# Will this change to a Trainium2 kernel pass its check?

The kernel runs 3 model parts in a row (cnx2, whispe, mpt1b) on the 8 cores of one Trainium2 chip. It is written with Tile and Bass and kept as a source tree under src/, which a build step joins into one file. The check builds it, runs it in the instruction-level simulator with the race detector on, and compares the outputs with a reference. The source before the change passes.

## The change

~~~diff
--- a/src/cnx2/conv.py
+++ b/src/cnx2/conv.py
@@ -8,32 +8,34 @@
         cols_ps = b[7][:].bitcast(BF)
         dve.wait(pe.mark(nc.tensor.transpose(cols_ps[:, :72], t["rows1"][:, :], ident[:72, :72])))
         m_cols = dve.mark(nc.vector.tensor_copy(t["cols1"][:, :], cols_ps[:, :72]))
-        m_move = dve.mark(nc.vector.tensor_copy(t["move"][:, :], t["move32"][:, :]))
-        pe.wait(m_move)
+        for lane in (act, pool, dve):
+            lane.wait(m_cols)
+        def diagonals(k):
+            marks = {}
+            for j in range(TAPS):
+                out, tap = t["diag"][:, k * TAPS + j, :], t["cols1"][:, COL_TAPS + j * 8 + k:COL_TAPS + j * 8 + k + 1]
+                if j < 4:
+                    marks[0] = dve.mark(nc.vector.tensor_scalar_mul(out, ident[:], tap))
+                elif j < 6:
+                    marks[1] = act.mark(nc.scalar.activation(out, ident[:], ACT.Copy, scale=tap))
+                else:
+                    marks[2] = pool.mark(nc.gpsimd.tensor_scalar_mul(out, ident[:], tap))
+            return marks.values()
+        m_diag = [diagonals(k) for k in range(2)]
+        pe.wait(dve.mark(nc.vector.tensor_copy(t["move"][:, :], t["move32"][:, :])))
         m_x = []
         for half, bank in ((0, b[0]), (1, b[6])):
-            ps = bank[:].bitcast(BF)
+            ps = bank[:]
             for k in range(4):
                 at = (4 * half + k) * 128
-                m = nc.tensor.transpose(ps[:, k * WINDOW:(k + 1) * WINDOW], t["xw"][:, at:at + 128], t["move"][:, :])
+                m = nc.tensor.matmul(ps[:, k * WINDOW:(k + 1) * WINDOW], t["xw"][:, at:at + 128], t["move"][:, :], start=True, stop=True)
             m = pe.mark(m)
             lane, copy = ((act, nc.scalar.copy), (dve, nc.vector.tensor_copy))[half]
             lane.wait(m)
             m_x.append(lane.mark(copy(xT[half][:].rearrange("p k c -> p (k c)"), ps[:, :4 * WINDOW])))
-        act.wait(m_cols)
-        pool.wait(m_cols)
-        dve.wait(m_cols)
+        m_diag += [diagonals(k) for k in range(2, 8)]
         for k in range(8):
-            marks = [m_x[k // 4]]
-            for j in range(TAPS):
-                out, tap = t["diag"][:, k * TAPS + j, :], t["cols1"][:, COL_TAPS + j * 8 + k:COL_TAPS + j * 8 + k + 1]
-                if j < 4:
-                    m_d = dve.mark(nc.vector.tensor_scalar_mul(out, ident[:], tap))
-                elif j < 6:
-                    m_a = act.mark(nc.scalar.activation(out, ident[:], ACT.Copy, scale=tap))
-                else:
-                    m_p = pool.mark(nc.gpsimd.tensor_scalar_mul(out, ident[:], tap))
-            pe.wait(*marks, m_d, m_a, m_p)
+            pe.wait(m_x[k // 4], *m_diag[k])
             o = b[1 + k // 4][:OWN, (k % 4) * 128:(k % 4 + 1) * 128]
             for j in range(TAPS):
                 m = nc.tensor.matmul(o, xT[k // 4][:, k % 4, j:j + OWN], t["diag"][:, k * TAPS + j, :], start=(j == 0), stop=(j == TAPS - 1))
--- /dev/null
+++ b/src/cnx2/fold.py
@@ -0,0 +1,8 @@
+def fold(g):
+    t, L, nc = g.t, g.lanes, g.nc
+    with L.section("cnx2.fold") as done:
+        for m in range(4):
+            k = L.dve.mark(nc.vector.tensor_mul(t["wdn1"][:, m, :], t["wdn1"][:, m, :], t["ls1"][:]))
+        done(k, t["wdn1"], t["ls1"])
+        done(L.pool.mark(nc.gpsimd.tensor_mul(t["brows"][0:1, :], t["brows"][0:1, :], t["ls1"][0:1, :])), t["brows"], t["ls1"])
+
--- a/src/cnx2/load.py
+++ b/src/cnx2/load.py
@@ -1,8 +1,7 @@
 from concourse import bass
 def window(g):
-    t, pid = g.t, g.pid
-    start = g.nc.s_assert_within(pid * 96 - (pid // 7) * 3 - ((pid + 7) // 8) * 3, 0, 666)
-    return [(t["xw"], [(t["xw"][:, :], g.ins["cnx2_x"][bass.ds(start, 102), :])]),
+    t, pid, x = g.t, g.pid, g.ins["cnx2_x"]
+    return [(t["xw"], [(t["xw"][0:112, :], x[bass.ds(pid * 92, 112), :]), (t["xw"][112:124, :], x[bass.ds(pid * 92 + 112, 12), :])]),
             (t["move32"], [(t["move32"][:, :], g.moves[bass.ds(pid, 1), :, :].rearrange("a i j -> (a i) j"))])]
 def vectors(g):
     t, ins = g.t, g.ins
@@ -11,20 +10,14 @@
         parts.append((t["rows1"][at:at + 8, :], ins[name][:].rearrange("(k c) -> k c", c=128)))
         at += 8
     return [(t["rows1"], parts)]
-def weights(g):
-    t, ins = g.t, g.ins
-    up = ins["cnx2_w_up0"][:, :].rearrange("(k p) n -> p k n", p=128)
-    down = ins["cnx2_w_down0"][:, :].rearrange("(k p) n -> p k n", p=128)
-    return [(t["wup1a"], [(t["wup1a"][:], up[:, 0:4, :])]), (t["wup1b"], [(t["wup1b"][:], up[:, 4:8, :])]), (t["wdn1"], [(t["wdn1"][:], down)])]
+def up_weights(g):
+    t, up = g.t, g.ins["cnx2_w_up0"][:, :].rearrange("(k p) n -> p k n", p=128)
+    return [(t[n], [(t[n][:, k:k + 2, :], up[:, at + k:at + k + 2, :]) for k in (0, 2)]) for n, at in (("wup1a", 0), ("wup1b", 4))]
+def down_weights(g):
+    t, down = g.t, g.ins["cnx2_w_down0"][:, :].rearrange("(k p) n -> p k n", p=128)
+    ls = g.ins["cnx2_ls0"][:].rearrange("(a c) -> a c", a=1).to_broadcast([128, 1024])
+    return [(t["wdn1"], [(t["wdn1"][:, k, :], down[:, k, :]) for k in range(4)]), (t["ls1"], [(t["ls1"][:], ls)])]
 def residual(g):
-    t, x = g.t, g.ins["cnx2_x"]
-    own = x[:, :].rearrange("(t r) c -> t r c", r=128)[:, bass.ds(g.pid * 16, 16), :]
-    ls = g.ins["cnx2_ls0"][:].rearrange("(h c) -> h c", h=2)
-    half = lambda n, h: slice(n * h, n * h + n)
-    col = lambda h: slice(512 * h, 512 * h + 512)
-    groups = []
-    for xr, lsr, rows, ts in (("xr1", "ls1", 64, range(4)), ("xr1B", "ls1B", 32, range(4, 6))):
-        groups.append((t[xr], [(t[xr][rows * h + 16 * (k - ts[0]):rows * h + 16 * (k - ts[0]) + 16, :], own[k, :, col(h)]) for h in range(2) for k in ts]))
-        groups.append((t[lsr], [(t[lsr][half(rows, h), :], ls[h:h + 1, :].to_broadcast([rows, 512])) for h in range(2)]))
-    return groups
+    t, own = g.t, g.ins["cnx2_x"][:, :].rearrange("(t r) c -> t r c", r=128)[:, bass.ds(g.pid * 16, 16), :]
+    return [(t["xr1"], [(t["xr1"][16 * k:16 * k + 16, :], own[k]) for k in range(6)])]
 
--- a/src/cnx2/merge.py
+++ b/src/cnx2/merge.py
@@ -1,19 +1,20 @@
-from src.common.consts import ALU
 def merge(g, rest):
     t, L, nc, b = g.t, g.lanes, g.nc, g.banks
     pe, act, dve, pool = L.all
-    rows, s = (32, "B") if rest else (64, "")
+    rows, at, s, bank = (32, 64, "B", b[7]) if rest else (64, 0, "", b[6])
     arrivals = [(t["yr1c"], k, 4 + k) for k in range(2)] if rest else [(t["yr1" + "ab"[k // 2]], k % 2, k) for k in range(4)]
-    tmp, y, ls, xr, bank = t["t1" + s], t["y0" + s], t["ls1" + s], t["xr1" + s], b[7 if rest else 6]
+    y = t["y0" + s]
     with L.section("cnx2.merge" + s) as done:
-        for h in range(2):
-            out, cols = bank[rows * h:rows * h + rows, :], slice(512 * h, 512 * h + 512)
-            nc.tensor.matmul(out, t["ones"][0:1, :rows], t["brows"][0:1, cols], start=True, stop=False)
-            for n, (yr, k, sel) in enumerate(arrivals):
+        half = [(bank[rows * h:rows * h + rows, :], slice(512 * h, 512 * h + 512)) for h in range(2)]
+        for out, cols in half:
+            nc.tensor.matmul(out, t["ident"][:96, at:at + rows], t["xr1"][:, cols], start=True, stop=False)
+        for out, cols in half:
+            nc.tensor.matmul(out, t["ones"][0:1, :rows], t["brows"][0:1, cols], start=False, stop=False)
+        for n, (yr, k, sel) in enumerate(arrivals):
+            for out, cols in half:
                 mm = nc.tensor.matmul(out, t["sel"][:, sel, :rows], yr[:, k, cols], start=False, stop=(n == len(arrivals) - 1))
         m = pe.mark(mm)
-        done(m, bank, t["ones"], t["brows"], t["sel"], *{id(a): a for a, _, _ in arrivals}.values())
-        dve.wait(m)
-        dve.wait(dve.mark(nc.vector.tensor_tensor(tmp[:], bank[:2 * rows, :], ls[:], ALU.mult)))
-        done(dve.mark(nc.vector.tensor_tensor(y[:], tmp[:], xr[:], ALU.add)), bank, tmp, ls, xr, y)
+        done(m, bank, t["ident"], t["xr1"], t["ones"], t["brows"], t["sel"], *{id(a): a for a, _, _ in arrivals}.values())
+        act.wait(m)
+        done(act.mark(nc.scalar.copy(y[:], bank[:2 * rows, :])), bank, y)
 
--- a/src/cnx2/plan.py
+++ b/src/cnx2/plan.py
@@ -1,17 +1,16 @@
 from src.common.consts import BF, F32
 PLAN = {
     "wup1a": ("wa", 0, [128, 4, 512], BF), "wup1b": ("wa", 4096, [128, 4, 512], BF), "wdn1": ("wa", 8192, [128, 4, 1024], BF),
-    "xw": ("hd", 0, [102, 1024], BF), "hid1": ("hd", 2048, [128, 4, 768], BF),
+    "xw": ("hd", 0, [124, 1024], BF), "hid1": ("hd", 2048, [128, 4, 768], BF),
     "diag": ("d", 0, [128, 56, 128], BF),
     "yp1a": ("d", 0, [128, 2, 1024], BF), "yp1b": ("d", 4096, [128, 2, 1024], BF), "yp1c": ("d", 8192, [128, 2, 1024], BF),
     "h1a": ("h1", 0, [128, 8, 4, 96], BF), "h1b": ("h1", 6144, [128, 8, 4, 96], BF),
     "yr1a": ("yr", 0, [128, 2, 1024], BF), "yr1b": ("yr", 4096, [128, 2, 1024], BF), "yr1c": ("yr", 8192, [128, 2, 1024], BF),
     "xT0": ("s1", 0, [128, 4, 102], BF), "xT1": ("s1", 832, [128, 4, 102], BF), "z1": ("s1", 1664, [96, 1024], BF),
     "hs1a": ("s1", 3712, [128, 4, 96], BF), "hs1b": ("s1", 4480, [128, 4, 96], BF),
-    "t1": ("s1", 1664, [128, 512], F32), "t1B": ("s1", 1664, [64, 512], F32),
-    "xr1": ("s1", 5248, [128, 512], BF), "xr1B": ("s1", 6272, [64, 512], BF),
-    "ls1": ("s1", 7296, [128, 512], BF), "ls1B": ("s1", 8320, [64, 512], BF),
-    "rows1": ("s1", 9344, [72, 128], BF), "move": ("s1", 9600, [102, 102], BF), "move32": ("s1", 11040, [102, 102], F32), "junk1": ("s1", 9856, [128, 384], BF),
+    "xr1": ("s1", 5248, [96, 1024], BF), "ls1": ("s1", 7296, [128, 1024], BF),
+    "rows1": ("s1", 9344, [72, 128], BF), "move": ("s1", 9600, [124, 102], BF), "move32": ("s1", 11040, [124, 102], F32),
+    "junk1": ("s1", 9856, [128, 384], BF),
     "st1": ("s1", 10624, [96, 2, 6], F32), "mv1": ("s1", 10688, [96, 2], F32), "rs1": ("s1", 10720, [96, 1], F32),
     "nm1": ("s1", 10752, [96, 1], F32), "sq1": ("s1", 10784, [128, 8], F32), "size1": ("s1", 10816, [128, 4], F32),
     "part1": ("s1", 10848, [128, 1], F32), "allp1": ("s1", 10880, [128, 8], F32), "tot1": ("s1", 10912, [128, 4], F32),
--- a/src/common/consts.py
+++ b/src/common/consts.py
@@ -10,42 +10,42 @@
     "ident": ("const", 0, [128, 128], BF), "ident32": ("const", 256, [128, 128], F32), "ones": ("const", 768, [128, 128], BF),
     "mean4096": ("const", 1024, [128, 128], F32), "pairs": ("const", 1536, [128, 2, 128], F32),
     "sel": ("const", 2560, [128, 6, 64], BF), "eps": ("const", 3328, [128, 2], F32),     "selrow": ("const", 3392, [128, 2, 128], BF), "ones32": ("const", 3904, [128, 1], F32), "row32": ("const", 6656, [1, 130], F32),
-    "halves": ("const", 7200, [128, 2, 16], BF),
+    "halves": ("const", 7200, [128, 2, 16], BF), "sign": ("const", 7264, [128, 1], F32), "mod16": ("const", 7296, [128, 16], F32),
     "cols1": ("const", 3936, [128, 72], F32), "cols2": ("const", 4224, [128, 48], F32), "cols3": ("const", 4416, [128, 16], F32),
     "bias3": ("const", 4480, [128, 2], F32), "dist3": ("const", 4512, [128, 1], F32), "slope3": ("const", 4544, [128, 2], BF),
     "brows": ("const", 4576, [97, 1024], BF), "power": ("const", 6624, [128, 2], F32),
 }
 def window_table():
-    r, i, j = np.arange(8)[:, None, None], np.arange(102)[None, :, None], np.arange(102)[None, None, :]
-    start = np.where(r == 0, 0, np.where(r == 7, 666, 96 * r - 3))
-    return (start + i == 96 * r - 3 + j).astype(np.float32)
-def pair_table():
-    p = np.arange(128)
-    same = (p[:, None] % 64 == p[None, :] % 64).astype(np.float32)
-    sign = np.where(p[:, None] < 64, 1.0, -1.0).astype(np.float32)
-    return np.stack([0.5 * same, 0.5 * same * sign], 1)
-def sel_table():
-    p, q = np.arange(128)[:, None, None], np.arange(64)[None, None, :]
-    t = np.arange(6)[None, :, None]
-    return ((p % 16 == q % 16) & (q // 16 == np.where(t < 4, t, t - 4))).astype(np.float32)
-def selrow_table():
-    p, q = np.arange(128)[:, None, None], np.arange(128)[None, None, :]
-    h = np.arange(2)[None, :, None]
-    return ((p % 64 == q % 64) & (p // 64 == h)).astype(np.float32)
-def build(nc, t):
+    r, i, j = np.arange(8)[:, None, None], np.arange(124)[None, :, None], np.arange(102)[None, None, :]
+    return (92 * r + i == 96 * r - 3 + j).astype(np.float32)
+def identities(nc, t):
     make_identity(nc, t["ident"][:])
     nc.vector.memset(t["ones"][:], 1.0)
     nc.vector.memset(t["power"][:, 0:1], -0.5)
     nc.vector.memset(t["power"][:, 1:2], 0.5)
-    nc.vector.memset(t["mean4096"][:], 1.0 / 4096)
-    nc.vector.memset(t["ones32"][:], 1.0)
-    nc.vector.memset(t["halves"][:], 0.0)
+def selections(nc, t):
+    v, ident, pairs, sel, selrow = nc.vector, t["ident"], t["pairs"], t["sel"], t["selrow"]
+    v.memset(t["mean4096"][:], 1.0 / 4096)
+    v.memset(t["ones32"][:], 1.0)
+    v.memset(t["halves"][:], 0.0)
     for h in range(2):
-        nc.vector.memset(t["halves"][:, h, 8 * h:8 * h + 8], 1.0)
-    nc.vector.memset(t["row32"][:, 0:128], 1.0)
-    nc.vector.memset(t["row32"][:, 128:129], 0.0)
-    nc.vector.memset(t["row32"][:, 129:130], 1e-5)
-    nc.vector.tensor_copy(t["ident32"][:], t["ident"][:])
-    for name, table in (("pairs", pair_table()), ("sel", sel_table()), ("selrow", selrow_table())):
-        nc.gpsimd.dma_start(out=t[name][:], in_=nc.inline_tensor(table, name=f"{name}_table")[:])
+        v.memset(t["halves"][:, h, 8 * h:8 * h + 8], 1.0)
+    v.memset(t["row32"][:, 0:128], 1.0)
+    v.memset(t["row32"][:, 128:129], 0.0)
+    v.memset(t["row32"][:, 129:130], 1e-5)
+    v.tensor_copy(t["ident32"][:], ident[:])
+    v.memset(t["sign"][0:64, :], 1.0)
+    v.memset(t["sign"][64:128, :], -1.0)
+    for h in range(2):
+        v.scalar_tensor_tensor(pairs[:, 0, 64 * h:64 * h + 64], ident[:, 0:64], 0.5, ident[:, 64:128], ALU.mult, ALU.add)
+    for h in range(2):
+        v.scalar_tensor_tensor(pairs[:, 0, 64 * h:64 * h + 64], ident[:, 64:128], -0.5, pairs[:, 0, 64 * h:64 * h + 64], ALU.mult, ALU.add)
+    v.tensor_scalar_mul(pairs[:, 1, :], pairs[:, 0, :], t["sign"][:, 0:1])
+    v.memset(selrow[:], 0.0)
+    for h in range(2):
+        v.tensor_scalar(selrow[64 * h:64 * h + 64, h, :], pairs[64 * h:64 * h + 64, 0, :], 2.0, None, ALU.mult)
+    v.memset(sel[:], 0.0)
+    v.reduce_sum(t["mod16"][:], ident[:].rearrange("p (g i) -> p i g", i=16), axis=AX.X)
+    for g in range(6):
+        v.tensor_copy(sel[:, g, 16 * (g % 4):16 * (g % 4) + 16], t["mod16"][:])
 
--- a/src/mpt1b/load.py
+++ b/src/mpt1b/load.py
@@ -2,13 +2,14 @@
 from src.mpt1b.config import CHUNKS, OUT_COLS, PER
 def cache(g, kind):
     src = g.ins[f"mpt1b_{kind.lower()}_past"][:, :, :, :].rearrange("b h s e -> s b h e")
-    return [(g.t[f"{kind}{c}"], [(g.t[f"{kind}{c}"][:], src[:, c * PER:(c + 1) * PER, :, :])]) for c in range(CHUNKS)]
+    half = PER // 2
+    return [(g.t[f"{kind}{c}"], [(g.t[f"{kind}{c}"][:, i:i + half, :, :], src[:, c * PER + i:c * PER + i + half, :, :]) for i in (0, half)]) for c in range(CHUNKS)]
 def weights(g):
     t, ins = g.t, g.ins
-    return [(t[f"w{n}3"], [(t[f"w{n}3"][:], ins[f"mpt1b_w_{n}"][:, :].rearrange("(k p) n -> p k n", p=128))]) for n in "qkv"]
+    return [(t[f"w{n}3"], [(t[f"w{n}3"][:, k:k + 4, :], ins[f"mpt1b_w_{n}"][:, :].rearrange("(k p) n -> p k n", p=128)[:, k:k + 4, :]) for k in range(0, 16, 4)]) for n in "qkv"]
 def out_weights(g):
     src = g.ins["mpt1b_w_o"][:, :].rearrange("(k p) (q c) -> q p k c", p=128, q=2)[:, :, :, bass.ds(g.pid * OUT_COLS, OUT_COLS)]
-    return [(g.t["wo3"], [(g.t["wo3"][:, :, q, :], src[q]) for q in range(2)])]
+    return [(g.t["wo3"], [(g.t["wo3"][:, k:k + 8, q, :], src[q][:, k:k + 8, :]) for k in (0, 8) for q in range(2)])]
 def vectors(g):
     t, ins = g.t, g.ins
     return [(t["rows3"], [(t["rows3"][:], ins["mpt1b_g_a"][:].rearrange("(k c) -> k c", c=128))]),
--- a/src/schedule.py
+++ b/src/schedule.py
@@ -1,6 +1,7 @@
 from src.cnx2 import load as load1
 from src.cnx2.conv import conv
 from src.cnx2.down import down
+from src.cnx2.fold import fold
 from src.cnx2.grn import scale, sizes
 from src.cnx2.merge import merge
 from src.cnx2.norm import norm
@@ -26,26 +27,30 @@
     nc, t, st = g.nc, g.t, g.stream
     st.issue("load.window", load1.window(g))
     st.issue("load.vectors1", load1.vectors(g), queue=nc.scalar)
-    consts.build(nc, t)
-    st.issue("load.weights1", load1.weights(g))
-    st.issue("load.vectors2", load2.vectors(g) + load2.bias_rows(g) + load1.residual(g))
-    st.issue("load.qkv2", load2.attention(g)[:1])
+    consts.identities(nc, t)
+    st.issue("load.up1", load1.up_weights(g))
+    g.K = load3.cache(g, "K")
+    st.issue("load.K", g.K[:4])
 def layer_1(g):
     t, b, st = g.t, g.banks, g.stream
     conv(g)
     norm(g)
+    st.issue("load.small", load2.vectors(g) + load2.bias_rows(g), queue=g.nc.scalar)
+    st.issue("load.down1", load1.down_weights(g))
+    consts.selections(g.nc, t)
+    for c in range(4):
+        flip(g, c, (b[3 + c % 2 * 2], b[4 + c % 2 * 2]))
     columns(g, "2", t["rows2"], config2.N_COLS, b[7], t["cols2"])
-    K = load3.cache(g, "K")
-    st.issue("load.K", K[:6], after=[t["h1b"]])
+    fold(g)
+    st.issue("load.K2", g.K[4:] + load2.qkv_weights(g) + load1.residual(g), after=[t["h1b"]])
     up(g)
     sizes(g)
-    for c in range(2):
-        flip(g, c, (b[4], b[5]))
-    st.issue("load.K2", K[6:] + load2.attention(g)[1:], after=[t["allp1"]])
+    flip(g, 4, (b[3], b[4]))
+    st.issue("load.o2", load2.out_weights(g), after=[t["allp1"]])
     scale(g)
     for c in range(3):
         down(g, c)
-    flip(g, 2, (b[4], b[5]))
+    flip(g, 5, (b[4], b[5]))
     merge(g, False)
 def enter_whispe(g):
     t, b, st = g.t, g.banks, g.stream
@@ -56,7 +61,7 @@
     for c in "ab":
         g.ex.gather(t["h2" + c][:], t["hs2" + c][:], "R p k c -> S p k R c")
     merge(g, True)
-    for c in range(3, 8):
+    for c in range(6, 8):
         flip(g, c, (b[3 + c % 2 * 2], b[4 + c % 2 * 2]))
     st.issue("load.mlp2", load2.mlp(g), after=[t["h2b"]])
     st.issue("load.weights3", load3.vectors(g) + load3.weights(g))
--- a/src/whispe/load.py
+++ b/src/whispe/load.py
@@ -9,12 +9,15 @@
     b, row = g.t["brows"], lambda n: g.ins[n][:].rearrange("(a c) -> a c", a=1)
     return [(b, [(b[0:1, :], row("cnx2_b_down0")), (b[ROW_O:ROW_O + 1, :], row("whispe_b_o")),
                  (b[ROW_DOWN:ROW_DOWN + 1, :], row("whispe_b_down")), (b[ROW_UP:ROW_UP + 1, :512], row("whispe_b_up"))])]
-def attention(g):
+def qkv_weights(g):
     t, ins = g.t, g.ins
-    by_tile = lambda n: ins[n][:, :].rearrange("(k p) n -> p k n", p=128)
-    return [(t["wqkv2"], [(t["wqkv2"][:, i, :, :], by_tile(f"whispe_w_{n}")) for i, n in enumerate("qkv")]), (t["wo2"], [(t["wo2"][:], by_tile("whispe_w_o"))])]
+    return [(t["wqkv2"], [(t["wqkv2"][:, i, :, :], by_tile(ins[f"whispe_w_{n}"])) for i, n in enumerate("qkv")])]
+def out_weights(g):
+    t, src = g.t, by_tile(g.ins["whispe_w_o"])
+    return [(t["wo2"], [(t["wo2"][:, k, :], src[:, k, :]) for k in range(8)])]
 def mlp(g):
-    t, ins = g.t, g.ins
-    by_tile = lambda n: ins[n][:, :].rearrange("(k p) n -> p k n", p=128)
-    return [(t["wup2"], [(t["wup2"][:], by_tile("whispe_w_up"))]), (t["wdn2"], [(t["wdn2"][:], by_tile("whispe_w_down"))])]
+    t, up, down = g.t, by_tile(g.ins["whispe_w_up"]), by_tile(g.ins["whispe_w_down"])
+    return [(t["wup2"], [(t["wup2"][:, k:k + 2, :], up[:, k:k + 2, :]) for k in range(0, 8, 2)]), (t["wdn2"], [(t["wdn2"][:, k, :], down[:, k, :]) for k in range(4)])]
+def by_tile(w):
+    return w[:, :].rearrange("(k p) n -> p k n", p=128)
 
~~~

## Review

The change moves loads, diag builds, table builds, flips and the layer-scale fold. This look asks which classes, functions and src imports the files of src/common hold.

~~~text
$ grep -rnE '^(class|    def|def) |^from src' src/common
src/common/transpose.py:1:from src.common.consts import ACT, ALU, BF
src/common/transpose.py:2:def to_channels(g, name, z, banks, outs, gain, bias):
src/common/transpose.py:23:def columns(g, key, rows, n, bank, cols):
src/common/norm.py:1:from src.common.consts import ALU
src/common/norm.py:2:def stats_plan(names, region, at):
src/common/norm.py:9:def pair_norm(g, key, src, z, bank, src_tensor):
src/common/arena.py:20:class Arena:
src/common/arena.py:21:    def __init__(self, nc, stack):
src/common/arena.py:26:    def place(self, name, region, at, shape, dtype):
src/common/arena.py:33:    def place_all(self, plan):
src/common/stream.py:1:class Stream:
src/common/stream.py:3:    def __init__(self, tc):
src/common/stream.py:7:    def _slot(self):
src/common/stream.py:10:    def issue(self, name, loads, after=(), queue=None):
src/common/order.py:2:class Lane:
src/common/order.py:3:    def __init__(self, tc, engine, name):
src/common/order.py:5:    def mark(self, inst):
src/common/order.py:9:    def wait(self, *marks):
src/common/order.py:16:class Lanes:
src/common/order.py:17:    def __init__(self, tc):
src/common/order.py:24:    def section(self, name):
src/common/root.py:1:from src.common.consts import BF
src/common/root.py:2:class Root:
src/common/root.py:3:    def __init__(self, g):
src/common/root.py:6:    def arrivals(self):
src/common/root.py:8:    def collect(self, name, src):
src/common/root.py:10:    def store(self, name, out, first, tiles):
src/common/consts.py:18:def window_table():
src/common/consts.py:22:def pair_table():
src/common/consts.py:27:def sel_table():
src/common/consts.py:31:def selrow_table():
src/common/consts.py:35:def build(nc, t):
src/common/exchange.py:2:class Exchange:
src/common/exchange.py:3:    def __init__(self, cc):
src/common/exchange.py:5:    def _send(self, dst, src, **how):
src/common/exchange.py:10:    def gather(self, dst, src, pattern, sizes=None):
src/common/exchange.py:12:    def scatter(self, dst, src, pattern, sizes=None):
~~~

The last look listed the helpers of src/common: arena.py places tiles, stream.py issues loads, order.py holds lanes and sections, exchange.py the exchange. This look asks for the full text of order.py, to see which waits its lanes and sections make.

~~~text
$ grep -rnE . src/common/order.py
1:from contextlib import contextmanager
2:class Lane:
3:    def __init__(self, tc, engine, name):
4:        self.engine, self.sem, self.n, self.base = engine, tc.alloc_semaphore(name), 0, 0
5:    def mark(self, inst):
6:        inst.then_inc(self.sem, 1)
7:        self.n += 1
8:        return self, self.n
9:    def wait(self, *marks):
10:        need = {}
11:        for lane, n in marks:
12:            need[lane] = max(n, need.get(lane, 0))
13:        for lane, n in need.items():
14:            if n > lane.base:
15:                self.engine.wait_ge(lane.sem, n - lane.base)
16:class Lanes:
17:    def __init__(self, tc):
18:        nc = tc.nc
19:        self.tc = tc
20:        self.pe, self.act, self.dve, self.pool = (
21:            Lane(tc, e, n) for e, n in ((nc.tensor, "pe"), (nc.scalar, "act"), (nc.vector, "dve"), (nc.gpsimd, "pool")))
22:        self.all = (self.pe, self.act, self.dve, self.pool)
23:    @contextmanager
24:    def section(self, name):
25:        table = {}
26:        def done(mark, *tensors):
27:            lane, n = mark
28:            table.setdefault((lane.sem, n - lane.base), []).extend(t[:] for t in tensors)
29:        with self.tc.tile_critical(name=name, done=table):
30:            yield done
31:            for lane in self.all:
32:                if lane.n > lane.base:
33:                    table.setdefault((lane.sem, lane.n - lane.base), [])
34:        for lane in self.all:
35:            lane.base = lane.n
~~~

order.py showed that a Lane counts its own marks, that waits are relative to the base at section start, and that only done tables name tensors at section end. This look asks how schedule.py orders the sections, the loads and their after lists.

~~~text
$ cat -n src/schedule.py | sed -n '1,80p'
1	from src.cnx2 import load as load1
2	from src.cnx2.conv import conv
3	from src.cnx2.down import down
4	from src.cnx2.grn import scale, sizes
5	from src.cnx2.merge import merge
6	from src.cnx2.norm import norm
7	from src.cnx2.up import up
8	from src.common import consts
9	from src.common.norm import pair_norm
10	from src.common.transpose import columns, to_channels
11	from src.mpt1b import load as load3, out as out3, qkv as qkv3
12	from src.mpt1b.cache import flip
13	from src.mpt1b.mix import mix
14	from src.mpt1b.scores import scores
15	from src.whispe import attend, config as config2, load as load2, mlp, mlp_first
16	from src.whispe.oproj import oproj
17	from src.whispe.qkv import qkv
18	def run(g):
19	    begin(g)
20	    layer_1(g)
21	    enter_whispe(g)
22	    first_rows(g)
23	    next_token(g)
24	    end(g)
25	def begin(g):
26	    nc, t, st = g.nc, g.t, g.stream
27	    st.issue("load.window", load1.window(g))
28	    st.issue("load.vectors1", load1.vectors(g), queue=nc.scalar)
29	    consts.build(nc, t)
30	    st.issue("load.weights1", load1.weights(g))
31	    st.issue("load.vectors2", load2.vectors(g) + load2.bias_rows(g) + load1.residual(g))
32	    st.issue("load.qkv2", load2.attention(g)[:1])
33	def layer_1(g):
34	    t, b, st = g.t, g.banks, g.stream
35	    conv(g)
36	    norm(g)
37	    columns(g, "2", t["rows2"], config2.N_COLS, b[7], t["cols2"])
38	    K = load3.cache(g, "K")
39	    st.issue("load.K", K[:6], after=[t["h1b"]])
40	    up(g)
41	    sizes(g)
42	    for c in range(2):
43	        flip(g, c, (b[4], b[5]))
44	    st.issue("load.K2", K[6:] + load2.attention(g)[1:], after=[t["allp1"]])
45	    scale(g)
46	    for c in range(3):
47	        down(g, c)
48	    flip(g, 2, (b[4], b[5]))
49	    merge(g, False)
50	def enter_whispe(g):
51	    t, b, st = g.t, g.banks, g.stream
52	    for h in range(2):
53	        g.ex.gather(t["yA"][:, h, :], t["y0"][64 * h:64 * h + 16, :], "R i c -> S (R i) c")
54	    pair_norm(g, "_2", t["y0"][:], t["z2"], b[5], t["y0"])
55	    to_channels(g, "whispe.enter", t["z2"], b[3:5], (t["hs2a"], t["hs2b"]), (t["cols2"], config2.COL_GA), config2.COL_BA)
56	    for c in "ab":
57	        g.ex.gather(t["h2" + c][:], t["hs2" + c][:], "R p k c -> S p k R c")
58	    merge(g, True)
59	    for c in range(3, 8):
60	        flip(g, c, (b[3 + c % 2 * 2], b[4 + c % 2 * 2]))
61	    st.issue("load.mlp2", load2.mlp(g), after=[t["h2b"]])
62	    st.issue("load.weights3", load3.vectors(g) + load3.weights(g))
63	    st.issue("load.V", load3.cache(g, "V") + load3.out_weights(g))
64	    qkv(g)
65	def first_rows(g):
66	    t, b = g.t, g.banks
67	    attend.scores(g, 0)
68	    attend.mix(g, 0)
69	    attend.scores(g, 1)
70	    attend.scores(g, 2)
71	    attend.mix(g, 1)
72	    oproj(g, True, b[0], t["x2A"])
73	    pair_norm(g, "_A", b[0][:], t["zA"], b[1], b[0])
74	    attend.scores(g, 3)
75	    to_channels(g, "whispe.chanA", t["zA"], b[1:3], (t["hAa"], t["hAb"]), (t["cols2"], config2.COL_GM), config2.COL_BM)
76	    mlp_first.up_down(g, b[0], b[1:3])
77	    attend.mix(g, 2)
78	    attend.scores(g, 4)
79	    attend.mix(g, 3)
80	    mlp_first.owned(g, b[0])
~~~

schedule.py showed load, section and after order; flips 0 to 2 ran in layer_1 and 3 to 7 in enter_whispe. The hazards to weigh first are tiles sharing bytes with early K, wqkv2, ls1 and xr1. This look asks where tiles and regions of the later layers lie.

~~~text
$ grep -rnE '"[a-z_]*[02-9A-Z][A-Za-z_0-9]*": ?\(|f"[^"]*": ?\(|REGION|"[a-z0-9]+": ?[0-9]+|^(PER|CHUNKS|OUT_COLS)|allocate|alloc_|place_all|f"[KV]T?\{' src
src/mpt1b/mix.py:6:    caches = [t[f"V{c}"] for c in range(8)]
src/mpt1b/config.py:4:CHUNKS = 8
src/mpt1b/config.py:5:PER = 64 // CHUNKS
src/mpt1b/config.py:6:OUT_COLS = 128
src/mpt1b/plan.py:4:    **{f"K{c}": ("ks", 4096 * c, [128, PER, 2, 128], BF) for c in range(CHUNKS)},
src/mpt1b/plan.py:5:    **{f"V{c}": ("ks", 4096 * c, [128, PER, 2, 128], BF) for c in range(CHUNKS)},
src/mpt1b/plan.py:6:    **{f"KT{c}": ("kt", 4096 * c, [128, PER, 2, 128], BF) for c in range(CHUNKS)},
src/mpt1b/plan.py:7:    "wq3": ("wa", 0, [128, 16, 256], BF), "wk3": ("wa", 8192, [128, 16, 256], BF), "wv3": ("d", 0, [128, 16, 256], BF),
src/mpt1b/plan.py:8:    "wo3": ("yr", 0, [128, 16, 2, 128], BF),
src/mpt1b/plan.py:9:    "rmix3": ("h1", 8192, [128, 8, 128], BF), "ry2": ("hd", 0, [128, 8, 128], F32),
src/mpt1b/plan.py:10:    "z3": ("s1", 0, [128, 512], BF),
src/mpt1b/plan.py:11:    "h3la": ("s1", 1024, [128, 4, 64], BF), "h3lb": ("s1", 1536, [128, 4, 64], BF), "h3ha": ("s1", 2048, [128, 4, 64], BF), "h3hb": ("s1", 2560, [128, 4, 64], BF),
src/mpt1b/plan.py:12:    "qT3": ("s1", 3072, [128, 128], BF), "prod3": ("s1", 3328, [128, 128], F32), "vT3": ("s1", 3840, [128, 128], F32),
src/mpt1b/plan.py:13:    "S3": ("s1", 4352, [128, 128], F32), "T3": ("s1", 4864, [128, 129], F32), "P3": ("s1", 5408, [128, 128], BF),
src/mpt1b/plan.py:14:    "pT3": ("s1", 5664, [128, 128], BF), "D3": ("s1", 5920, [128, 128], BF), "mix3": ("s1", 6176, [128, 128], BF),
src/mpt1b/plan.py:15:    "o3": ("s1", 6432, [128, 128], F32), "y1r": ("s1", 6944, [128, 1024], BF), "y2": ("s1", 8992, [128, 1024], BF),
src/mpt1b/plan.py:16:    "rows3": ("s1", 11264, [16, 128], BF), "mx3": ("s1", 11520, [128, 1], F32), "sm3": ("s1", 11552, [128, 1], F32),
src/mpt1b/cache.py:6:    K, KT = t[f"K{c}"], t[f"KT{c}"]
src/mpt1b/scores.py:7:    caches = [t[f"KT{c}"] for c in range(8)]
src/main.py:29:            t.update(arena.place_all(plan))
src/cnx2/down.py:15:    g.ex.scatter(t["yr1" + "abc"[c]][:], yp[:], "R (S i) t c -> S (R i) t c", sizes={"i": 16})
src/cnx2/plan.py:9:    "xT0": ("s1", 0, [128, 4, 102], BF), "xT1": ("s1", 832, [128, 4, 102], BF), "z1": ("s1", 1664, [96, 1024], BF),
src/cnx2/plan.py:14:    "rows1": ("s1", 9344, [72, 128], BF), "move": ("s1", 9600, [102, 102], BF), "move32": ("s1", 11040, [102, 102], F32), "junk1": ("s1", 9856, [128, 384], BF),
src/cnx2/plan.py:19:    "y0": ("s2", 0, [128, 512], BF), "y0B": ("s2", 1024, [64, 512], BF),
src/common/arena.py:3:REGIONS, _at = {}, 0
src/common/arena.py:17:    REGIONS[_name] = (_at, _bytes)
src/common/arena.py:30:        start, room = REGIONS[region]
src/common/arena.py:32:        return self.nc.alloc_sbuf_tensor_at(name, shape, dtype, offset=self.base + start + at)
src/common/arena.py:33:    def place_all(self, plan):
src/common/stream.py:5:        self.ring = [tc.alloc_semaphore(f"load{i}") for i in range(self.DEPTH)]
src/common/stream.py:6:        self.gate, self.next = tc.alloc_semaphore("gate"), 0
src/common/order.py:4:        self.engine, self.sem, self.n, self.base = engine, tc.alloc_semaphore(name), 0, 0
src/common/consts.py:10:    "ident": ("const", 0, [128, 128], BF), "ident32": ("const", 256, [128, 128], F32), "ones": ("const", 768, [128, 128], BF),
src/common/consts.py:11:    "mean4096": ("const", 1024, [128, 128], F32), "pairs": ("const", 1536, [128, 2, 128], F32),
src/common/consts.py:12:    "sel": ("const", 2560, [128, 6, 64], BF), "eps": ("const", 3328, [128, 2], F32),     "selrow": ("const", 3392, [128, 2, 128], BF), "ones32": ("const", 3904, [128, 1], F32), "row32": ("const", 6656, [1, 130], F32),
src/common/consts.py:14:    "cols1": ("const", 3936, [128, 72], F32), "cols2": ("const", 4224, [128, 48], F32), "cols3": ("const", 4416, [128, 16], F32),
src/common/consts.py:15:    "bias3": ("const", 4480, [128, 2], F32), "dist3": ("const", 4512, [128, 1], F32), "slope3": ("const", 4544, [128, 2], BF),
src/whispe/mlp.py:27:    g.ex.scatter(t["yr2" + "ab"[c]][:], yp[:], "R (S i) t c -> S (R i) t c", sizes={"i": 16})
src/whispe/plan.py:4:    "wqkv2": ("wb", 0, [128, 3, 8, 128], BF), "wo2": ("wb", 6144, [128, 8, 1024], BF),
src/whispe/plan.py:5:    "wup2": ("wb", 22528, [128, 8, 512], BF), "wdn2": ("wb", 30720, [128, 4, 1024], BF),
(58 lines in all)
~~~

Plans showed K and V share ks, wq3 and wk3 lie in wa, wqkv2 and wo2 in wb, K0-7 at 4096 steps. Region sizes and the rest of the whispe plan remain unseen. This look asks how loads are queued, gated and counted, in stream.py.

~~~text
$ grep -rnE . src/common/stream.py
1:class Stream:
2:    DEPTH = 40
3:    def __init__(self, tc):
4:        self.tc, self.nc = tc, tc.nc
5:        self.ring = [tc.alloc_semaphore(f"load{i}") for i in range(self.DEPTH)]
6:        self.gate, self.next = tc.alloc_semaphore("gate"), 0
7:    def _slot(self):
8:        self.next += 1
9:        return self.ring[(self.next - 1) % self.DEPTH]
10:    def issue(self, name, loads, after=(), queue=None):
11:        queue, table = queue or self.nc.sync, {}
12:        assert len(loads) <= self.DEPTH
13:        with self.tc.tile_critical(name=name, done=table):
14:            if after:
15:                queue.keepalive_nop([queue.lower_ap(t[:]) for t in after])
16:                queue.nop().then_inc(self.gate, 1)
17:                table[(self.gate, 1)] = [t[:] for t in after]
18:            for tensor, parts in loads:
19:                slot = self._slot()
20:                for out, src in parts:
21:                    queue.dma_start(out=out, in_=src).then_inc(slot, 16)
22:                table[(slot, 16 * len(parts))] = [tensor[:]]
~~~

The lines of stream.py answer how loads are gated. This look asks for the rest of the whispe plan, above all which whispe tiles lie in s1, wb and the other regions beside xr1, ls1 and wqkv2.

~~~text
$ grep -rnE . src/whispe/plan.py
1:from src.common.consts import BF, F32
2:from src.common.norm import stats_plan
3:PLAN = {
4:    "wqkv2": ("wb", 0, [128, 3, 8, 128], BF), "wo2": ("wb", 6144, [128, 8, 1024], BF),
5:    "wup2": ("wb", 22528, [128, 8, 512], BF), "wdn2": ("wb", 30720, [128, 4, 1024], BF),
6:    "yp2a": ("wb", 6144, [128, 2, 1024], BF), "yp2b": ("wb", 10240, [128, 2, 1024], BF),
7:    "yr2a": ("wb", 14336, [128, 2, 1024], BF), "yr2b": ("wb", 18432, [128, 2, 1024], BF),
8:    "h2a": ("h1", 0, [128, 4, 8, 64], BF), "h2b": ("h1", 4096, [128, 4, 8, 64], BF),
9:    "hma": ("h1", 0, [128, 8, 4, 64], BF), "hmb": ("h1", 4096, [128, 8, 4, 64], BF),
10:    "yA": ("h1", 8192, [128, 2, 512], BF), "rmixA": ("h1", 10240, [128, 8, 64], BF), "rmix": ("h1", 11264, [128, 8, 64], BF),
11:    "rypAa": ("hd", 4096, [128, 256], BF), "rypAb": ("hd", 4608, [128, 256], BF), "rsA": ("hd", 5120, [128, 512], BF),
12:    "hid2": ("d", 8192, [128, 4, 512], BF),
13:    "rows2": ("s1", 12288, [48, 128], BF),
14:    "z2": ("s2", 2048, [128, 512], BF), "zA": ("s2", 3072, [128, 512], BF), "zB": ("s2", 2048, [128, 512], BF),
15:    "hs2a": ("s2", 4096, [128, 4, 64], BF), "hs2b": ("s2", 4608, [128, 4, 64], BF),
16:    "qT": ("s2", 5120, [128, 512], BF), "kT": ("s2", 6144, [128, 512], BF), "v2": ("s2", 7168, [128, 4, 128], BF),
17:    "P0": ("s2", 8192, [128, 512], BF), "P1": ("s2", 9216, [128, 512], BF),
18:    "PT0": ("s2", 10240, [128, 4, 128], BF), "PT1": ("s2", 11264, [128, 4, 128], BF),
19:    "mixA": ("s2", 12288, [128, 64], BF), "mixT": ("s2", 12416, [128, 8, 4, 16], BF), "x2A": ("s2", 13440, [128, 512], F32),
20:    "hAa": ("s2", 15488, [128, 4, 64], BF), "hAb": ("s2", 16000, [128, 4, 64], BF), "hidA": ("s2", 16512, [128, 4, 64], BF),
21:    "ypAa": ("s2", 17024, [128, 256], BF), "ypAb": ("s2", 17536, [128, 256], BF), "sA": ("s2", 17024, [16, 512], BF), "y1A": ("s2", 18048, [128, 512], BF),
22:    "x2B": ("s2", 19072, [128, 512], F32), "hsBa": ("s2", 21120, [128, 4, 64], BF), "hsBb": ("s2", 21632, [128, 4, 64], BF),
23:    "y1": ("s2", 22144, [128, 512], BF),
24:    **{n: (*where, F32) for n, where in stats_plan(("_2", "_A", "_3", "_B"), "s2", 23168).items()},
25:    **{n: ("s2", 23680 + 32 * i, [128, 1], F32) for i, n in enumerate(("mx0", "mx1", "sm0", "sm1"))},
26:}
27:ARRIVALS = ("h2a", "h2b", "hma", "hmb", "yA", "rmixA", "rmix", "rypAa", "rypAb", "rsA", "yr2a", "yr2b")
~~~

stream.py showed one ring semaphore per load with 16 counts per part, DEPTH 40; whispe plan showed z2 and hs2 in s2, not s1. Hazard: selections now run after norm. This look asks who reads those constants, names removed tiles, or imports AX.

~~~text
$ grep -rnE '"(mean4096|ones32|halves|row32|ident32|pairs|selrow|sel|power|eps|xr1B?|ls1B?|t1B?|wdn1|mod16|sign|move)"\]|\bAX\b|consts\.build|window_table' src
src/mpt1b/scores.py:1:from src.common.consts import ACT, ALU, AX
src/mpt1b/scores.py:17:        nc.tensor.matmul(b_t[:, PAST:PAST + 1], t["prod3"][:], t["ones32"][:, 0:1], start=True, stop=True)
src/mpt1b/scores.py:19:        m = pe.mark(nc.tensor.transpose(b_t[:, :PAST], S[:], t["ident32"][:]))
src/mpt1b/scores.py:20:        done(m, *caches, t["qT3"], t["prod3"], t["ones32"], t["ident32"], S, b_s, b_t)
src/mpt1b/scores.py:22:        act.wait(dve.mark(nc.vector.reduce_max(mx[:], b_t[:, :PAST + 1], axis=AX.X, negate=True)))
src/mpt1b/out.py:7:            m = pe.mark(nc.tensor.matmul(banks[h][:], t["selrow"][:, h, :], t["y1A"][:], start=True, stop=True))
src/mpt1b/out.py:10:        done(m, t["selrow"], t["y1A"], *banks)
src/main.py:32:            pid=nc.sync.partition_id(), moves=nc.inline_tensor(consts.window_table(), name="moves"),
src/cnx2/down.py:4:    hid, w, yp = t["hid1"], t["wdn1"], t["yp1" + "abc"[c]]
src/cnx2/norm.py:13:        m = pool.mark(nc.gpsimd.tensor_tensor(rs[:, :], rs[:, :], t["power"][:OWN, 0:1], ALU.pow))
src/cnx2/norm.py:36:        done((pool, pool.n), rs, t["power"])
src/cnx2/grn.py:2:from src.common.consts import ALU, AX
src/cnx2/grn.py:10:        dve.wait(pool.mark(nc.gpsimd.tensor_tensor(size[:], tot[:], t["power"][:, 1:2].to_broadcast([128, 4]), ALU.pow)))
src/cnx2/grn.py:11:        done(dve.mark(nc.vector.reduce_sum(part[:], size[:], axis=AX.X)), sq, tot, size, part)
src/cnx2/grn.py:12:        done((pool, pool.n), tot, size, t["power"])
src/cnx2/grn.py:19:        m = pe.mark(nc.tensor.matmul(bank[:, 0:8], t["mean4096"][:, :], t["allp1"][:, :], start=True, stop=True))
src/cnx2/grn.py:20:        done(m, t["mean4096"], t["allp1"], bank)
src/cnx2/grn.py:22:        dve.wait(dve.mark(nc.vector.reduce_sum(inv[:], bank[:, 0:8], axis=AX.X)))
src/cnx2/merge.py:13:                mm = nc.tensor.matmul(out, t["sel"][:, sel, :rows], yr[:, k, cols], start=False, stop=(n == len(arrivals) - 1))
src/cnx2/merge.py:15:        done(m, bank, t["ones"], t["brows"], t["sel"], *{id(a): a for a, _, _ in arrivals}.values())
src/cnx2/conv.py:11:        m_move = dve.mark(nc.vector.tensor_copy(t["move"][:, :], t["move32"][:, :]))
src/cnx2/conv.py:18:                m = nc.tensor.transpose(ps[:, k * WINDOW:(k + 1) * WINDOW], t["xw"][:, at:at + 128], t["move"][:, :])
src/cnx2/conv.py:42:        done((pe, pe.n), ident, t["diag"], t["xw"], t["move"], t["rows1"], b[0], b[6], b[7])
src/cnx2/conv.py:44:        done((dve, dve.n), ident, t["cols1"], t["diag"], t["move"], t["move32"], t["xT1"], b[6], b[7])
src/cnx2/load.py:18:    return [(t["wup1a"], [(t["wup1a"][:], up[:, 0:4, :])]), (t["wup1b"], [(t["wup1b"][:], up[:, 4:8, :])]), (t["wdn1"], [(t["wdn1"][:], down)])]
src/schedule.py:29:    consts.build(nc, t)
src/common/norm.py:16:        nc.tensor.matmul(bank[:, 0:2], t["pairs"][:, 0, :], mv[:, 0:2], start=True, stop=False)
src/common/norm.py:17:        nc.tensor.matmul(bank[:, 0:2], t["row32"][:, 0:128], t["row32"][:, 128:130], start=False, stop=True)
src/common/norm.py:18:        dve.wait(pe.mark(nc.tensor.matmul(bank[:, 2:3], t["pairs"][:, 1, :], mv[:, 0:1], start=True, stop=True)))
src/common/norm.py:21:        dve.wait(pool.mark(nc.gpsimd.tensor_tensor(rs[:], rs[:], t["power"][:, 0:1], ALU.pow)))
src/common/norm.py:23:        done((pe, pe.n), mv, t["pairs"], t["row32"], bank)
src/common/norm.py:24:        done((pool, pool.n), rs, t["power"])
src/common/consts.py:8:AX = mybir.AxisListType
src/common/consts.py:18:def window_table():
src/common/consts.py:38:    nc.vector.memset(t["power"][:, 0:1], -0.5)
src/common/consts.py:39:    nc.vector.memset(t["power"][:, 1:2], 0.5)
src/common/consts.py:40:    nc.vector.memset(t["mean4096"][:], 1.0 / 4096)
src/common/consts.py:41:    nc.vector.memset(t["ones32"][:], 1.0)
src/common/consts.py:42:    nc.vector.memset(t["halves"][:], 0.0)
src/common/consts.py:44:        nc.vector.memset(t["halves"][:, h, 8 * h:8 * h + 8], 1.0)
(51 lines in all)
~~~

The forty lines shown have norm.py reading power, which stays in identities; AX is defined in consts.py line 8; the last lines of the list were cut. Bank use by the moved flips is open. This look asks which banks and done entries the cnx2 sections hold.

~~~text
$ grep -rnE 'banks|bank\b|\bb\[|section\(|done\(|lanes|L\.all' src/cnx2
src/cnx2/down.py:2:    t, L, nc, b = g.t, g.lanes, g.nc, g.banks
src/cnx2/down.py:3:    pe, act, dve, pool = L.all
src/cnx2/down.py:5:    with L.section(f"cnx2.down{c}") as done:
src/cnx2/down.py:8:            bank = b[(4 * c + i) % 6]
src/cnx2/down.py:10:                mm = nc.tensor.matmul(bank[:], hid[:, m, tile * 128:(tile + 1) * 128], w[:, m, h * 512:(h + 1) * 512], start=(m == 0), stop=(m == 3))
src/cnx2/down.py:13:            done(lane.mark(copy(yp[:, i // 2, h * 512:(h + 1) * 512], bank[:])), bank, yp)
src/cnx2/down.py:14:        done((pe, pe.n), hid, w, *(b[(4 * c + i) % 6] for i in range(4)))
src/cnx2/norm.py:4:    t, L, nc, b = g.t, g.lanes, g.nc, g.banks
src/cnx2/norm.py:5:    pe, act, dve, pool = L.all
src/cnx2/norm.py:7:    with L.section("cnx2.norm") as done:
src/cnx2/norm.py:8:        nc.vector.bn_stats(st[:, 0, :], b[1][:OWN, :])
src/cnx2/norm.py:9:        dve.wait(dve.mark(nc.vector.bn_stats(st[:, 1, :], b[2][:OWN, :])))
src/cnx2/norm.py:16:        m_z0 = dve.mark(nc.vector.tensor_scalar(z[:, :512], b[1][:OWN, :], mv[:, 0:1], rs[:, 0:1], ALU.subtract, ALU.mult))
src/cnx2/norm.py:18:        m_z1 = act.mark(nc.scalar.activation(z[:, 512:], b[2][:OWN, :], ACT.Identity, bias=nm[:, 0:1], scale=rs[:, 0:1]))
src/cnx2/norm.py:19:        for c, (lane, m_z, bank, hs) in enumerate(((dve, m_z0, b[3], t["hs1a"]), (act, m_z1, b[4], t["hs1b"]))):
src/cnx2/norm.py:20:            ps = bank[:].bitcast(BF)
src/cnx2/norm.py:32:            done(lane.mark(m), hs, bank, b[1 + c], t["cols1"])
src/cnx2/norm.py:33:        done((pe, pe.n), z, t["ident"], b[3], b[4])
src/cnx2/norm.py:34:        done((dve, dve.n), st, mv, rs, nm, z, b[2])
src/cnx2/norm.py:35:        done((act, act.n), rs, nm, z)
src/cnx2/norm.py:36:        done((pool, pool.n), rs, t["power"])
src/cnx2/grn.py:5:    t, L, nc = g.t, g.lanes, g.nc
src/cnx2/grn.py:6:    pe, act, dve, pool = L.all
src/cnx2/grn.py:8:    with L.section("cnx2.sizes") as done:
src/cnx2/grn.py:11:        done(dve.mark(nc.vector.reduce_sum(part[:], size[:], axis=AX.X)), sq, tot, size, part)
src/cnx2/grn.py:12:        done((pool, pool.n), tot, size, t["power"])
src/cnx2/grn.py:15:    t, L, nc, b = g.t, g.lanes, g.nc, g.banks
src/cnx2/grn.py:16:    pe, act, dve, pool = L.all
src/cnx2/grn.py:17:    size, inv, sc, hid, bank = t["size1"], t["inv1"], t["sc1"], t["hid1"], b[7]
src/cnx2/grn.py:18:    with L.section("cnx2.scale") as done:
src/cnx2/grn.py:19:        m = pe.mark(nc.tensor.matmul(bank[:, 0:8], t["mean4096"][:, :], t["allp1"][:, :], start=True, stop=True))
src/cnx2/grn.py:20:        done(m, t["mean4096"], t["allp1"], bank)
src/cnx2/grn.py:22:        dve.wait(dve.mark(nc.vector.reduce_sum(inv[:], bank[:, 0:8], axis=AX.X)))
src/cnx2/grn.py:31:        done(mk, size, inv, sc, hid, bank, t["cols2"])
src/cnx2/merge.py:3:    t, L, nc, b = g.t, g.lanes, g.nc, g.banks
src/cnx2/merge.py:4:    pe, act, dve, pool = L.all
src/cnx2/merge.py:7:    tmp, y, ls, xr, bank = t["t1" + s], t["y0" + s], t["ls1" + s], t["xr1" + s], b[7 if rest else 6]
src/cnx2/merge.py:8:    with L.section("cnx2.merge" + s) as done:
src/cnx2/merge.py:10:            out, cols = bank[rows * h:rows * h + rows, :], slice(512 * h, 512 * h + 512)
src/cnx2/merge.py:15:        done(m, bank, t["ones"], t["brows"], t["sel"], *{id(a): a for a, _, _ in arrivals}.values())
(63 lines in all)
~~~

The cnx2 lines showed norm on banks 1 to 4, scale on bank 7, down on b[(4*c+i)%6], and sizes naming no bank in its two done lines; up was cut off. Conv loses m_move, m_d, m_a and m_p. This look asks whether later lines of conv.py still use them and whom its done entries cover.

~~~text
$ cat -n src/cnx2/conv.py | sed -n '1,50p'
1	from src.cnx2.config import COL_TAPS, OWN, TAPS, WINDOW
2	from src.common.consts import ACT, BF
3	def conv(g):
4	    t, L, nc, b = g.t, g.lanes, g.nc, g.banks
5	    pe, act, dve, pool = L.all
6	    ident, xT = t["ident"], (t["xT0"], t["xT1"])
7	    with L.section("cnx2.conv") as done:
8	        cols_ps = b[7][:].bitcast(BF)
9	        dve.wait(pe.mark(nc.tensor.transpose(cols_ps[:, :72], t["rows1"][:, :], ident[:72, :72])))
10	        m_cols = dve.mark(nc.vector.tensor_copy(t["cols1"][:, :], cols_ps[:, :72]))
11	        m_move = dve.mark(nc.vector.tensor_copy(t["move"][:, :], t["move32"][:, :]))
12	        pe.wait(m_move)
13	        m_x = []
14	        for half, bank in ((0, b[0]), (1, b[6])):
15	            ps = bank[:].bitcast(BF)
16	            for k in range(4):
17	                at = (4 * half + k) * 128
18	                m = nc.tensor.transpose(ps[:, k * WINDOW:(k + 1) * WINDOW], t["xw"][:, at:at + 128], t["move"][:, :])
19	            m = pe.mark(m)
20	            lane, copy = ((act, nc.scalar.copy), (dve, nc.vector.tensor_copy))[half]
21	            lane.wait(m)
22	            m_x.append(lane.mark(copy(xT[half][:].rearrange("p k c -> p (k c)"), ps[:, :4 * WINDOW])))
23	        act.wait(m_cols)
24	        pool.wait(m_cols)
25	        dve.wait(m_cols)
26	        for k in range(8):
27	            marks = [m_x[k // 4]]
28	            for j in range(TAPS):
29	                out, tap = t["diag"][:, k * TAPS + j, :], t["cols1"][:, COL_TAPS + j * 8 + k:COL_TAPS + j * 8 + k + 1]
30	                if j < 4:
31	                    m_d = dve.mark(nc.vector.tensor_scalar_mul(out, ident[:], tap))
32	                elif j < 6:
33	                    m_a = act.mark(nc.scalar.activation(out, ident[:], ACT.Copy, scale=tap))
34	                else:
35	                    m_p = pool.mark(nc.gpsimd.tensor_scalar_mul(out, ident[:], tap))
36	            pe.wait(*marks, m_d, m_a, m_p)
37	            o = b[1 + k // 4][:OWN, (k % 4) * 128:(k % 4 + 1) * 128]
38	            for j in range(TAPS):
39	                m = nc.tensor.matmul(o, xT[k // 4][:, k % 4, j:j + OWN], t["diag"][:, k * TAPS + j, :], start=(j == 0), stop=(j == TAPS - 1))
40	            if k % 4 == 3:
41	                done(pe.mark(m), b[1 + k // 4], xT[k // 4])
42	        done((pe, pe.n), ident, t["diag"], t["xw"], t["move"], t["rows1"], b[0], b[6], b[7])
43	        done((act, act.n), ident, t["cols1"], t["diag"], b[0], t["xT0"])
44	        done((dve, dve.n), ident, t["cols1"], t["diag"], t["move"], t["move32"], t["xT1"], b[6], b[7])
45	        done((pool, pool.n), ident, t["cols1"], t["diag"])
~~~

conv.py lines 42 to 45 use none of the removed marks, and cover diag and ident for all four lanes. Merge now opens both halves of one PSUM bank before either closes. This look asks what lib/concourse says about accumulation groups, starts and pending zero state.

~~~text
$ grep -rnE 'accumulation group|accum.*group|zero.?region|pending.?zero|has_written|start flag|start=True.*(bank|clear|zero)|overwrit.*psum' lib/concourse
(library or docs, not printed)
~~~

The search pointed to kernels/einsum.py lines 599, 600 and 718: by its comments, a start clears the written flags, not the data, across the full 2KB bank that holds the slice, and that kernel's packed path keeps one group per bank and row block. This look asks what docs/ says on start, and whether other partitions of the bank are touched.

~~~text
$ grep -rnE 'has_written|has-written|written (bit|flag)|start=|start flag|accumulation (group|flag)|`start`' docs
(library or docs, not printed)
~~~

docs/trainium-docs/memories/02-psum.md lines 14 and 156 limit a start to its bank and 32-partition quadrants; merge halves of 64 or 32 rows never share one. Open: mod16 ends at 7296+16*4=7360 in const, and flip's banks. This look asks for region sizes and flip's lines.

~~~text
$ grep -rnE '\("[a-z0-9]+", [0-9]+ ?[-+*0-9 ]*\)|_bytes|_name\b|room|start \+ at|\bKT\b|\bK\[|def flip|section\(.*(flip|cnx2\.up|f"mpt1b)|for _name|"const": |nc\.partition_id|s_assert_within|const=' src
src/mpt1b/plan.py:6:    **{f"KT{c}": ("kt", 4096 * c, [128, PER, 2, 128], BF) for c in range(CHUNKS)},
src/mpt1b/cache.py:3:def flip(g, c, banks):
src/mpt1b/cache.py:6:    K, KT = t[f"K{c}"], t[f"KT{c}"]
src/mpt1b/cache.py:7:    with L.section(f"mpt1b.flip{c}") as done:
src/mpt1b/cache.py:11:                m = nc.tensor.transpose(ps[:, i * 128:(i + 1) * 128], K[:, b0 + i // 2, i % 2, :], t["ident"][:])
src/mpt1b/cache.py:13:            out = KT[:, b0:b0 + PER // 2, :, :].rearrange("p b h s -> p (b h s)")
src/mpt1b/cache.py:14:            done(lane.mark(copy(out, ps[:, :])), KT, banks[half])
src/mpt1b/scores.py:7:    caches = [t[f"KT{c}"] for c in range(8)]
src/main.py:32:            pid=nc.sync.partition_id(), moves=nc.inline_tensor(consts.window_table(), name="moves"),
src/cnx2/up.py:8:    with L.section("cnx2.up") as done:
src/cnx2/load.py:4:    start = g.nc.s_assert_within(pid * 96 - (pid // 7) * 3 - ((pid + 7) // 8) * 3, 0, 666)
src/schedule.py:39:    st.issue("load.K", K[:6], after=[t["h1b"]])
src/schedule.py:44:    st.issue("load.K2", K[6:] + load2.attention(g)[1:], after=[t["allp1"]])
src/common/arena.py:4:for _name, _bytes in (
src/common/arena.py:5:    ("const", 8192),
src/common/arena.py:6:    ("wa", 16384),
src/common/arena.py:7:    ("wb", 38912),
src/common/arena.py:8:    ("ks", 32768),
src/common/arena.py:9:    ("kt", 32768),
src/common/arena.py:10:    ("d", 14336),
src/common/arena.py:11:    ("h1", 12288),
src/common/arena.py:12:    ("hd", 8192),
src/common/arena.py:13:    ("yr", 12288),
src/common/arena.py:14:    ("s1", 12544),
src/common/arena.py:15:    ("s2", 23808),
src/common/arena.py:17:    REGIONS[_name] = (_at, _bytes)
src/common/arena.py:18:    _at += _bytes
src/common/arena.py:30:        start, room = REGIONS[region]
src/common/arena.py:31:        assert at % 32 == 0 and at + size <= room, (name, at, size, room)
src/common/arena.py:32:        return self.nc.alloc_sbuf_tensor_at(name, shape, dtype, offset=self.base + start + at)
src/common/root.py:5:        self.bufs = {n: g.nc.dram_tensor(f"root_{n}", [8, rows, 512], BF) for n, rows in (("y0", 128), ("y0B", 64), ("y1", 128))}
~~~

The arena lines answered the sizes: const has 8192 bytes, offsets must divide by 32, and 7264 and 7296 do; flip puts its transposes in PSUM and writes KT. The bank lines of up.py were not shown. The question is what the check prints for the changed kernel.

## Verdict

1. The change moves loads, flips and table builds, builds the diagonals of k = 0 and 1 early, turns window transposes into matmuls, and folds the layer scale into wdn1 and brows.
2. Memory: mod16 ends at 7296+16*4=7360, below the 8192 of const (arena.py 5, 31). xr1 ends at 5248+1024*2=7296, where ls1 starts; ls1 ends at 7296+1024*2=9344, where rows1 starts. z2 and hs2a lie in s2 (whispe plan 14-15), so xr1 likely survives to merge(True).
3. Conv: lane waits on m_cols precede the diagonals, the PE waits cover move, xT and every diagonal, and lines 42-45 use no removed mark.
4. Tables: norm.py reads power, which stays in identities; the printed readers of mean4096, pairs, sel and selrow come after selections.
5. Loads: stream.py gives each load a slot, 16 per part; the ring has 40. pid is a sync value, and the loads using it stay on sync. The last window ends just before row 7*92+124=768.
6. The heaviest risk is merge opening both halves of one bank. 02-psum.md lines 14 and 156 limit start to bank and 32-partition quadrants; 0-63 and 64-127, or 0-31 and 32-63, are disjoint, so the residual survives.
7. Still open: up.py's banks, Tile's tracking of section inputs, and bf16 rounding in fold; each is likely harmless. The kernel likely passes.

Forecast: passes.

## The check

~~~text
tile_stack_cnx2_whispe_mpt1b.py: 36 modules, 1076 lines
Relative error of output 0 in the simulator: 2.859e-03
Relative error of output 1 in the simulator: 4.528e-03
Relative error of output 2 in the simulator: 5.828e-03
1 passed
~~~

## What the pass rests on

The check printed 1 passed, with relative errors up to 5.828e-03. The early diagonals on act, which formerly followed a PE wait, now rest on the m_cols wait. This look asks where the simulator raises for unwritten SBUF bytes and for races.

~~~text
$ grep -rnE 'uninitialized|class RaceCondition|RaceCondition\(|raise.*[Rr]ace' lib/concourse
(library or docs, not printed)
~~~

This look asks what the changed conv.py now prints for the m_cols wait and for the diagonals.

~~~text
$ grep -rnE 'wait|mark\(|def diagonals|m_diag' src/cnx2/conv.py
9:        dve.wait(pe.mark(nc.tensor.transpose(cols_ps[:, :72], t["rows1"][:, :], ident[:72, :72])))
10:        m_cols = dve.mark(nc.vector.tensor_copy(t["cols1"][:, :], cols_ps[:, :72]))
12:            lane.wait(m_cols)
13:        def diagonals(k):
18:                    marks[0] = dve.mark(nc.vector.tensor_scalar_mul(out, ident[:], tap))
20:                    marks[1] = act.mark(nc.scalar.activation(out, ident[:], ACT.Copy, scale=tap))
22:                    marks[2] = pool.mark(nc.gpsimd.tensor_scalar_mul(out, ident[:], tap))
24:        m_diag = [diagonals(k) for k in range(2)]
25:        pe.wait(dve.mark(nc.vector.tensor_copy(t["move"][:, :], t["move32"][:, :])))
32:            m = pe.mark(m)
34:            lane.wait(m)
35:            m_x.append(lane.mark(copy(xT[half][:].rearrange("p k c -> p (k c)"), ps[:, :4 * WINDOW])))
36:        m_diag += [diagonals(k) for k in range(2, 8)]
38:            pe.wait(m_x[k // 4], *m_diag[k])
43:                done(pe.mark(m), b[1 + k // 4], xT[k // 4])
~~~

The search showed both an unwritten-read check and RaceCondition in lib/concourse, not which speaks first. In conv.py line 12 puts the m_cols wait on the three lanes; act has its first diagonals at line 20 before line 34. The question is what the check prints when act loses this wait.

Line 12 of conv.py makes act wait for m_cols, the DVE copy that writes cols1. Before the change, the act copy of xT0 waited on PE, whose transposes waited on m_move, a later DVE mark, so the wait was covered. Now two rounds of act diagonals come before that copy, so only this wait orders their read of cols1 as scale after the DVE write. Without it, act should start the first diagonal while cols1 is still unwritten.

~~~diff
--- a/src/cnx2/conv.py
+++ b/src/cnx2/conv.py
@@ -8,7 +8,7 @@
         cols_ps = b[7][:].bitcast(BF)
         dve.wait(pe.mark(nc.tensor.transpose(cols_ps[:, :72], t["rows1"][:, :], ident[:72, :72])))
         m_cols = dve.mark(nc.vector.tensor_copy(t["cols1"][:, :], cols_ps[:, :72]))
-        for lane in (act, pool, dve):
+        for lane in (pool, dve):
             lane.wait(m_cols)
         def diagonals(k):
             marks = {}
~~~

The check should fail in the simulator at an act diagonal in cnx2.conv: likely a read of cols1 reported as uninitialized, since act runs ahead of the DVE copy; the alternative is a RaceCondition between that read and the copy.

~~~text
tile_stack_cnx2_whispe_mpt1b.py: 36 modules, 1076 lines
E   concourse.bass_interp.WorkerFailure: Worker process crashed during simulation: 1 (exit code 1), 2 (exit code 1), 3 (exit code 1), 4 (exit code 1), 5 (exit code 1), 6 (exit code 1), 7 (exit code 1), 8 (exit code 1)
E   Worker 1 raised RuntimeError: Attempt to read data for sbuf tensor timed_kernel/cols1_107 (id: 20) accessed memory that's uninitialized [len(self.mem_ids) = 181]
E   caused by RuntimeError: in instruction I-329: OpDebugInfo(OpDebugInfoData { op_name: None, tensorizer_id: None, filename: Some("tile_stack_cnx2_whispe_mpt1b.py"), lineno: Some(206), bass_funcname: Some("cnx2_conv__conv.<locals>.diagonals"), kernel_name: Some("test_tile_stack_cnx2_whispe_mpt1b:timed_kernel"), 
E   (The other workers' errors are in this exception's `raised`, and on stderr.)
1 failed
~~~

## Why

In src/cnx2/conv.py the changed kernel emits the diagonals of k = 0 and 1 before act copies xT0; for j = 4 and 5 act builds them, reading cols1 as scale. The dve copy marked m_cols writes cols1, and act waits for that mark before its first diagonal. The changed kernel passed; with act alone taken out of that wait, the check failed, and worker 1 raised an uninitialized read of cols1 in diagonals. This bears out the act wait. The runs do not isolate the waits of pool and dve, the moved loads and tables, the fold, or the two open halves in merge. The source before the change and the changed version passed with act waiting for m_cols before its diagonals, and the changed version without that act wait failed.

Read before the verdict: src/schedule.py:1-80, src/cnx2/conv.py:1-50.
